# Will this change to a Trainium2 kernel pass its check?

The kernel runs 4 model parts in a row (deberta, vae, musicgen, opt350) on the 8 cores of one Trainium2 chip. It is written with Tile and Bass and kept as a source tree under src/, which a build step joins into one file. The check builds it, runs it in the instruction-level simulator with the race detector on, and compares the outputs with a reference. The source before the change passes.

## The change

~~~diff
--- a/src/common/consts.py
+++ b/src/common/consts.py
@@ -23,7 +23,7 @@
         total = sum(widths[k] for k in self.rest)
         self.eye32 = arena.place("eye32", [128, 128], F32, offset)
         self.eye = arena.place("eye", [128, 128], BF, offset + 512)
-        self.ones32 = arena.place("ones32", [128, 128], F32, offset + 768)
+        self.ones = arena.place("ones", [128, 128], BF, offset + 768)
         self.all32 = arena.place("tables32", [128, total], F32, offset + 1280)
         low = -(-(offset + 1280 + 4 * total) // 32) * 32
         self.all = arena.place("tables", [128, total], BF, low)
@@ -36,7 +36,7 @@
             at += widths[k]
     def load_eye(self, stream):
         nc = self.nc
-        nc.vector.memset(self.ones32[:], 1.0)
+        nc.vector.memset(self.ones[:], 1.0)
         stream.load(self.eye32, (self.eye32[:], self.eye_data[:, :]))
         nc.vector.tensor_copy(self.eye[:], self.eye32[:])
     def load_rest(self, stream):
--- a/src/common/exchange.py
+++ b/src/common/exchange.py
@@ -1,4 +1,7 @@
+from concourse import mybir
+from concourse.libnrt import PhysicalAddress, get_dma_mask_from_physical, logical_to_physical_core_id
 GROUPS = [list(range(8))]
+NODES = 256
 class Exchange:
     def __init__(self, k, outs, sems):
         self.k = k
@@ -15,8 +18,21 @@
         self.cc.wait_inc(self.cc.sems[i], inc, acquire=[out])
     def gather(self, i, out, in_, pattern):
         self.wait(i, self.send(i, out, in_, repeat=pattern), out)
+    def collect(self, i, out, slot, in_):
+        arrived = self.cc.sems[i]
+        for arm in self.k.tc.SwitchCoreId([mybir.EngineType.Pool], n=NODES):
+            rank, to = home(arm)
+            self.cc.remote_dma(slot(rank), in_, remote_sem=arrived, **to)
+            if rank == 0:
+                self.cc.wait_inc(arrived, 4 * 16 + 4 * 8, acquire=[out])
     def scatter(self, i, out, in_, pattern, **sizes):
         self.wait(i, self.send(i, out, in_, rearrange=pattern, sizes=sizes or None), out)
+def home(arm):
+    rank = arm.logical % 8
+    to = logical_to_physical_core_id(arm.logical - rank, arm.node_id_4, trn_type="TRN2")
+    pa = PhysicalAddress.from_phys(to, node_id=arm.node_id_4)
+    mask = get_dma_mask_from_physical(arm.pa.phys, to)
+    return rank, dict(pid=pa.pnc, routing_id=pa.rid, dma_engine_mask=mask)
 def gather(k, out, in_, pattern):
     with Exchange(k, [out], 1) as x:
         x.gather(0, out, in_, pattern)
--- a/src/common/norm.py
+++ b/src/common/norm.py
@@ -1,20 +1,21 @@
 from concourse import mybir
 ALU, ACT = mybir.AluOpType, mybir.ActivationFunctionType
-def normalize(k, s, z, c, sq, stat, banks, eps, ready, parts):
+def normalize(k, s, z, zb, c, sq, stat, banks, eps, ready, parts):
     nc, (_, blocks, n) = k.nc, z.shape
     pe, act, dve = s.pe, s.act, s.dve
     mean, var = (k.arena.bank(b)[:, 0:n] for b in banks)
     spread = lambda ap, m: ap.unsqueeze(1).to_broadcast([128, m, n])
     for b in range(blocks):
-        pe.after(*ready[b])
-        mm = nc.tensor.matmul(mean, k.consts.ones32[:], z[:, b, :], start=b == 0, stop=b == blocks - 1)
+        if b == 0 or ready[b] != ready[b - 1]:
+            pe.after(*ready[b])
+        mm = nc.tensor.matmul(mean, k.consts.ones[:], zb[:, b, :], start=b == 0, stop=b == blocks - 1)
     dve.after(pe, pe.up(mm))
     for b0, b1 in parts:
         out = nc.vector.scalar_tensor_tensor(c[:, b0:b1, :], spread(mean, b1 - b0), -1.0 / (blocks * 128), z[:, b0:b1, :], ALU.mult, ALU.add)
         act.after(dve, dve.up(out))
         pe.after(act, act.up(nc.scalar.activation(sq[:, b0:b1, :], c[:, b0:b1, :], ACT.Square)))
         for b in range(b0, b1):
-            mm = nc.tensor.matmul(var, k.consts.ones32[:], sq[:, b, :], start=b == 0, stop=b == blocks - 1)
+            mm = nc.tensor.matmul(var, k.consts.ones[:], sq[:, b, :], start=b == 0, stop=b == blocks - 1)
     dve.after(pe, pe.up(mm))
     act.after(dve, dve.up(nc.vector.tensor_scalar(stat, var, 1.0 / (blocks * 128), eps, ALU.mult, ALU.add)))
     act.up(nc.scalar.activation(stat, stat, ACT.Ln))
--- a/src/deberta/ffn.py
+++ b/src/deberta/ffn.py
@@ -3,10 +3,11 @@
 from src.deberta.config import EPS, HALF, HB, KB, MINE
 ALU, ACT = mybir.AluOpType, mybir.ActivationFunctionType
 PARTS = ((0, 3), (3, 6))
-def residual(k, s, m, bias, x, z):
+def residual(k, s, m, bias, x, d):
     s.dve.after(s.pe)
-    out = k.nc.vector.scalar_tensor_tensor(z[:, m, :], k.arena.bank(m)[:, 0:MINE], k.dp.col(bias, m), x[:, m, :], ALU.add, ALU.add)
-    return s.dve, s.dve.up(out)
+    out = k.nc.vector.scalar_tensor_tensor(d.z[:, m, :], k.arena.bank(m)[:, 0:MINE], k.dp.col(bias, m), x[:, m, :], ALU.add, ALU.add)
+    s.act.after(s.dve, s.dve.up(out))
+    return s.act, s.act.up(k.nc.scalar.copy(d.zb[:, m, :], d.z[:, m, :]))
 def scaled(k, s, d, out, gain, bias, finished):
     for engine, (b0, b1), n in zip((s.act, s.dve), PARTS, finished):
         engine.after(s.dve, n)
@@ -30,16 +31,13 @@
             for j in range(2):
                 mm = nc.tensor.matmul(k.arena.bank(m)[:, 0:MINE], d.w_oB[:, j, 128 * m:128 * m + 128], slots[:, j, 160:320], start=False, stop=j == 1)
             pe.up(mm)
-            ready.append(residual(k, s, m, "b_o", d.xoT, d.z))
-        finished = normalize(k, s, d.z, d.work, d.sq, d.stat[:], (6, 7), EPS, ready, PARTS)
+            ready.append(residual(k, s, m, "b_o", d.xoT, d))
+        finished = normalize(k, s, d.z, d.zb, d.work, d.sq, d.stat[:], (6, 7), EPS, ready, PARTS)
         scaled(k, s, d, d.x1b, "g_a", "b_a", finished)
-        act_done = s.act.n
-        s.act.last(d.x1b, d.work)
         for b in range(KB):
             dve.up(nc.vector.tensor_scalar(d.x1[:, b, :], d.work[:, b, :], k.dp.col("g_a", b), k.dp.col("b_a", b), ALU.mult, ALU.add))
-        assert act_done
-        s.pe.last(d.gotA, d.gotB, d.w_oA, d.w_oB, d.z, d.sq, k.arena.psum, k.consts.ones32)
-        s.act.last(d.work, d.sq, d.stat, d.x1b, k.dp.cols)
+        s.pe.last(d.gotA, d.gotB, d.w_oA, d.w_oB, d.zb, d.sq, k.arena.psum, k.consts.ones)
+        s.act.last(d.z, d.zb, d.work, d.sq, d.stat, d.x1b, k.dp.cols)
         s.dve.last(d.gotB, d.xoT, d.z, d.work, d.stat, d.x1, d.x1b, k.arena.psum, k.dp.cols)
 def expand(k, d):
     nc = k.nc
@@ -64,11 +62,11 @@
             for a in range(HB):
                 mm = nc.tensor.matmul(k.arena.bank(m)[:, 0:MINE], d.w_down[a // 6][:, a % 6, 128 * m:128 * m + 128], d.hid[:, a, :], start=a == 0, stop=a == HB - 1)
             s.pe.up(mm)
-            ready.append(residual(k, s, m, "b_down", d.x1, d.z))
-        finished = normalize(k, s, d.z, d.work, d.sq, d.stat[:], (6, 7), EPS, ready, PARTS)
+            ready.append(residual(k, s, m, "b_down", d.x1, d))
+        finished = normalize(k, s, d.z, d.zb, d.work, d.sq, d.stat[:], (6, 7), EPS, ready, PARTS)
         scaled(k, s, d, d.y0T, "g_m", "b_m", finished)
-        s.pe.last(*d.w_down, d.hid, d.z, d.sq, k.arena.psum, k.consts.ones32)
-        s.act.last(d.work, d.sq, d.stat, d.y0T, k.dp.cols)
+        s.pe.last(*d.w_down, d.hid, d.zb, d.sq, k.arena.psum, k.consts.ones)
+        s.act.last(d.z, d.zb, d.work, d.sq, d.stat, d.y0T, k.dp.cols)
         s.dve.last(d.z, d.work, d.stat, d.x1, d.y0T, k.arena.psum, k.dp.cols)
 def turn_back(k, d):
     nc = k.nc
--- a/src/deberta/layer.py
+++ b/src/deberta/layer.py
@@ -1,7 +1,7 @@
 from src.common.arena import BF
-from src.common.exchange import Exchange, gather
+from src.common.exchange import Exchange
 from src.deberta import attention, ffn, qkv
-from src.deberta.config import KB
+from src.deberta.config import HALF, KB
 def project_and_mix(k, d):
     qkv.project(k, d)
     qkv.pick_own(k, d)
@@ -22,14 +22,15 @@
         send()
         for i in range(2):
             x.wait(i, incs[i], outs[i][0])
-def send_out(k, d):
-    nc, out = k.nc, k.outs[0]
-    got = nc.dram_tensor("y0_all", [16, 80, KB * 128], BF)
-    gather(k, got[:, :, :], d.y0[:], "R t p c -> S (R p) t c")
-    halves = got[:, :, :].rearrange("(r p) t c -> p r t c", p=2)
+def home_buffer(k, d):
+    d.got_y0 = k.nc.dram_tensor("y0_all", [8, 2, HALF, KB * 128], BF)
+    return d.got_y0[:, :, :, :], lambda rank: d.got_y0[rank].rearrange("p t c -> t p c"), d.y0[:]
+def store_output(k, d):
+    out, only = k.outs[0], dict(cond=k.nc.sync.partition_id() == 0)
     for p in range(2):
-        nc.sync.dma_start(out=out[128 * p:128 * p + 128, :].rearrange("(r t) c -> r t c", t=16), in_=halves[p, :, 0:16, :])
+        rows = out[128 * p:128 * p + 128, :].rearrange("(r t) c -> r t c", t=16)
+        k.nc.sync.dma_start(out=rows, in_=d.got_y0[:, p, 0:16, :], **only)
         for r in range(4):
-            rows = out[256 + 256 * r + 128 * p:384 + 256 * r + 128 * p, :]
-            nc.sync.dma_start(out=rows.rearrange("(r t) c -> r t c", t=64), in_=halves[p, 2 * r:2 * r + 2, 16:80, :])
+            rows = out[256 + 256 * r + 128 * p:384 + 256 * r + 128 * p, :].rearrange("(r t) c -> r t c", t=64)
+            k.nc.sync.dma_start(out=rows, in_=d.got_y0[2 * r:2 * r + 2, p, 16:80, :], **only)
 
--- a/src/deberta/plan.py
+++ b/src/deberta/plan.py
@@ -45,7 +45,8 @@
         self.x1 = at("d_x1", [128, KB, MINE], F32, o + 7_680)
         self.x1b = at("d_x1b", [128, KB, MINE], BF, o + 13_440)
         o += 15_360
-        self.sq = at("d_sq", [128, KB, MINE], F32, o + 10_240)
+        self.sq = at("d_sq", [128, KB, MINE], BF, o + 10_240)
+        self.zb = at("d_zb", [128, KB, MINE], BF, o + 12_160)
         self.hid = at("d_hid", [128, HB, MINE], BF, o)
         self.stat = at("d_stat", [128, MINE], F32, o + 7_680)
         self.y0T = at("d_y0T", [128, KB, MINE], BF, o + 8_320)
--- a/src/musicgen/layer.py
+++ b/src/musicgen/layer.py
@@ -6,12 +6,13 @@
             k.stream.load(m.mem, (m.mem[:], k.ins["musicgen_mem"][:, :]))
         else:
             k.stream.rows(m.w[n], k.ins["musicgen_w_" + n][:, :])
-def run(k, m, y1_all, xT):
+def run(k, m, y1_all, xT, collected):
     flat = m.tail[:].rearrange("p a t -> p (a t)")
-    with Exchange(k, [m.got[0][:], m.got[1][:], m.got_tail[:], m.got_rows[:]], 4) as x:
+    with Exchange(k, [m.got[0][:], m.got[1][:], m.got_tail[:], m.got_rows[:], collected[0]], 5) as x:
         embed.take_rows(k, m, y1_all)
         attention.to_itself(k, m)
         x.gather(0, m.got[0][:], m.mix[0][:], "R p c -> S p R c")
+        x.collect(4, *collected)
         attention.to_memory(k, m)
         x.gather(1, m.got[1][:], m.mix[1][:], "R p c -> S p R c")
         mlp.expand(k, m)
--- a/src/musicgen/mlp.py
+++ b/src/musicgen/mlp.py
@@ -11,11 +11,6 @@
         pe, act, dve = s.pe, s.act, s.dve
         steps = project_out(k, s, m, m.got[1], "co")
         ready = normed(k, s, m, "m", steps)
-        tail = turned_tail(bank(7))
-        for a in range(KB):
-            mm = nc.tensor.matmul(tail[:, a, :], m.x[:, 128 * a:128 * a + 128], k.consts.eye32[:, T - TAIL:T], start=True, stop=True)
-        dve.after(pe, pe.up(mm))
-        turned = dve.up(nc.vector.tensor_copy(m.xT_tail[:], tail))
         for a in range(KB):
             pe.after(*ready[a])
             for b in range(HB):
@@ -25,6 +20,11 @@
         for b in range(HB):
             act.after(pe, pe.n - HB + 1 + b)
             act.up(nc.scalar.activation(m.hid[:, b, :], bank(2 + b)[:, 0:T], ACT.Gelu_apprx_tanh))
+        tail = turned_tail(bank(7))
+        for a in range(KB):
+            mm = nc.tensor.matmul(tail[:, a, :], m.x[:, 128 * a:128 * a + 128], k.consts.eye32[:, T - TAIL:T], start=True, stop=True)
+        dve.after(pe, pe.up(mm))
+        turned = dve.up(nc.vector.tensor_copy(m.xT_tail[:], tail))
         pe.after(act)
         tail = turned_tail(bank(6))
         for a in range(KB):
--- a/src/opt350/plan.py
+++ b/src/opt350/plan.py
@@ -34,7 +34,8 @@
         self.z = at("o_z", [128, KB, B], F32, o)
         self.work = at("o_work", [128, KB, B], F32, o + 768)
         self.x1 = at("o_x1", [128, KB, B], F32, o + 1_536)
-        self.sq = at("o_sq", [128, KB, B], F32, OPT_WORK + 2_400)
+        self.sq = at("o_sq", [128, KB, B], BF, o + 2_304)
+        self.zb = at("o_zb", [128, KB, B], BF, OPT_WORK + 2_400)
         self.x1b = at("o_x1b", [128, KB, B], BF, o + 2_688)
         self.stat = at("o_stat", [128, B], F32, o + 3_072)
         self.hid = at("o_hid", [128, HB, B], BF, o + 3_168)
--- a/src/opt350/tail.py
+++ b/src/opt350/tail.py
@@ -18,8 +18,11 @@
     nc, dve = k.nc, s.dve
     ps = k.arena.bank(1)[:, 0:KB * B]
     dve.after(s.pe, fold_senders(k, s, ps, o.got[n]))
-    step = dve, dve.up(nc.vector.tensor_tensor(o.z[:], ps.rearrange("p (a t) -> p a t", t=B), wide(k.op.span(bias, KB)), ALU.add))
-    normalize(k, s, o.z, o.work, o.sq, o.stat[:], (2, 3), EPS, [step] * KB, ((0, KB),))
+    total = lambda out: nc.vector.tensor_tensor(out[:], ps.rearrange("p (a t) -> p a t", t=B), wide(k.op.span(bias, KB)), ALU.add)
+    step = dve, dve.up(total(o.zb))
+    dve.up(total(o.z))
+    dve.after(dve)
+    normalize(k, s, o.z, o.zb, o.work, o.sq, o.stat[:], (2, 3), EPS, [step] * KB, ((0, KB),))
     dve.after(dve)
     dve.up(nc.vector.tensor_tensor(o.work[:], o.work[:], wide(k.op.span(gain, KB)), ALU.mult))
     dve.after(dve)
@@ -45,9 +48,9 @@
         pe.after(act)
         dve.after(dve)
         parts(k, s, o, 1, lambda a: [(o.w["down"][:, b, block(a)], o.hid[:, b, :]) for b in range(HB)], o.x1)
-        s.pe.last(o.w["up"], o.w["down"], o.x1b, o.hid, o.got[0], o.z, o.sq, k.consts.eye, k.consts.ones32, k.arena.psum)
+        s.pe.last(o.w["up"], o.w["down"], o.x1b, o.hid, o.got[0], o.zb, o.sq, k.consts.eye, k.consts.ones, k.arena.psum)
         s.act.last(o.work, o.sq, o.stat, o.hid, k.op.cols, k.arena.psum)
-        s.dve.last(o.z, o.work, o.stat, o.x1, o.x1b, o.part[1], k.op.cols, k.arena.psum)
+        s.dve.last(o.z, o.zb, o.work, o.stat, o.x1, o.x1b, o.part[1], k.op.cols, k.arena.psum)
 def result(k, o):
     nc = k.nc
     with k.sections.open("o_result") as s:
@@ -61,8 +64,8 @@
             e.after(pe, pe.up(mm))
             copy = nc.scalar.copy if half == 0 else nc.vector.tensor_copy
             e.up(copy(o.y[:, 512 * half:512 * half + 512], ps))
-        s.pe.last(o.x1b, o.got[1], o.z, o.sq, k.consts.eye, k.consts.ones32, k.arena.psum)
+        s.pe.last(o.x1b, o.got[1], o.zb, o.sq, k.consts.eye, k.consts.ones, k.arena.psum)
         s.act.last(o.work, o.sq, o.stat, o.y, k.arena.psum)
-        s.dve.last(o.z, o.work, o.stat, o.x1b, o.y, k.op.cols, k.arena.psum)
+        s.dve.last(o.z, o.zb, o.work, o.stat, o.x1b, o.y, k.op.cols, k.arena.psum)
     nc.sync.dma_start(out=k.outs[3][:, :], in_=o.y[:])
 
--- a/src/schedule.py
+++ b/src/schedule.py
@@ -70,8 +70,8 @@
         opt350.load_down(k, o)
         embed.keys_of_memory(k, m)
         opt_attention.turn_keys(k, o)
-        musicgen.run(k, m, e.y1_all, o.xT)
+        musicgen.run(k, m, e.y1_all, o.xT, deberta.home_buffer(k, d))
         opt350.run(k, o)
         musicgen.send_out(k, m)
-        deberta.send_out(k, d)
+        deberta.store_output(k, d)
 
~~~

## Review

The diff adds Exchange.collect, which sends with remote_dma and waits only where rank is 0, on a semaphore of the exchange. How does Exchange acquire and wait on its semaphores, and what do send and wait do around the new method?

~~~text
$ cat -n src/common/exchange.py | sed -n '1,40p'
1	GROUPS = [list(range(8))]
2	class Exchange:
3	    def __init__(self, k, outs, sems):
4	        self.k = k
5	        self.collective = k.tc.collective(replica_groups=GROUPS, shared_outs=outs, sems=sems)
6	    def __enter__(self):
7	        self.cc = self.collective.__enter__()
8	        return self
9	    def __exit__(self, *error):
10	        return self.collective.__exit__(*error)
11	    def send(self, i, out, in_, **pattern):
12	        self.inc = self.cc.remote_dma_broadcast_einops(out, in_, remote_sem=self.cc.sems[i], **pattern)
13	        return self.inc
14	    def wait(self, i, inc, out):
15	        self.cc.wait_inc(self.cc.sems[i], inc, acquire=[out])
16	    def gather(self, i, out, in_, pattern):
17	        self.wait(i, self.send(i, out, in_, repeat=pattern), out)
18	    def scatter(self, i, out, in_, pattern, **sizes):
19	        self.wait(i, self.send(i, out, in_, rearrange=pattern, sizes=sizes or None), out)
20	def gather(k, out, in_, pattern):
21	    with Exchange(k, [out], 1) as x:
22	        x.gather(0, out, in_, pattern)
23	def scatter(k, out, in_, pattern, **sizes):
24	    with Exchange(k, [out], 1) as x:
25	        x.scatter(0, out, in_, pattern, **sizes)
~~~

Exchange lines 5 to 19 pass all semaphores and outputs to k.tc.collective and each wait names one semaphore index. The diff places collect(4) between gather(0) and gather(1) of musicgen/layer.py: where are the other waits?

~~~text
$ cat -n src/musicgen/layer.py | sed -n '1,50p'
1	from src.common.exchange import Exchange
2	from src.musicgen import attention, embed, mlp
3	def load(k, m, *names):
4	    for n in names:
5	        if n == "mem":
6	            k.stream.load(m.mem, (m.mem[:], k.ins["musicgen_mem"][:, :]))
7	        else:
8	            k.stream.rows(m.w[n], k.ins["musicgen_w_" + n][:, :])
9	def run(k, m, y1_all, xT):
10	    flat = m.tail[:].rearrange("p a t -> p (a t)")
11	    with Exchange(k, [m.got[0][:], m.got[1][:], m.got_tail[:], m.got_rows[:]], 4) as x:
12	        embed.take_rows(k, m, y1_all)
13	        attention.to_itself(k, m)
14	        x.gather(0, m.got[0][:], m.mix[0][:], "R p c -> S p R c")
15	        attention.to_memory(k, m)
16	        x.gather(1, m.got[1][:], m.mix[1][:], "R p c -> S p R c")
17	        mlp.expand(k, m)
18	        x.gather(2, m.got_tail[:], flat, "R p c -> S p R c")
19	        mlp.contract(k, m)
20	        x.scatter(3, m.got_rows[:], m.part[:], "R (S p) c -> S (R p) c", p=16)
21	    mlp.take_tail(k, m, xT)
22	def send_out(k, m):
23	    mlp.fold_rows(k, m)
24	    with Exchange(k, [m.y2[:]], 1) as x:
25	        x.gather(0, m.y2[:], m.y2_mine[:], "R p c -> S (R p) c")
26	    k.nc.sync.dma_start(out=k.outs[2][:, :], in_=m.y2[:])
~~~

The earlier read showed that Exchange relies on the library for remote_dma_broadcast_einops, wait_inc and the collective, and the diff adds remote_dma. Which files and lines in lib/concourse define remote_dma, wait_inc, collective and SwitchCoreId, on which the new collect method depends?

~~~text
$ grep -rnE 'def (remote_dma|wait_inc|collective|SwitchCoreId|remote_dma_broadcast|get_dma_mask_from_physical|logical_to_physical_core_id|partition_id)|class .*Collective' lib/concourse
(library or docs, not printed)
~~~

The lib grep pointed to tile.py line 603 for the collective context, 727 for wait_inc, 1108 for remote_dma, 2266 and 2623. musicgen/layer.py lines 11 to 20 show semaphore indices 0 to 3 are distinct from 4. How does wait_inc in the context count?

~~~text
$ cat -n lib/concourse/tile.py | sed -n '715,794p'
(library or docs, not printed)
~~~

The wait_inc text says that a use after a switch waits for the largest total over the arms, and that the join pads the others, but not how padding is done. The same grep pointed to tile.py 1108 for remote_dma: what does remote_dma add to the remote semaphore per call, and what mask limits it?

~~~text
$ cat -n lib/concourse/tile.py | sed -n '1106,1150p'
(library or docs, not printed)
~~~

The diff calls tc.SwitchCoreId, which the lib grep placed at tile.py line 2623. How does SwitchCoreId join arms, and what does it promise for semaphores?

~~~text
$ cat -n lib/concourse/tile.py | sed -n '2623,2700p'
(library or docs, not printed)
~~~

The diff has 4 * 16 + 4 * 8, and the wait_inc text speaks of padding. Which lines of docs state the increment per send for a DMA engine mask and how the join pads the semaphore of other arms?

~~~text
$ grep -rnE 'dma_engine_mask|pads? (the )?(other|slot|arm)|popcount|count_ones|get_dma_mask' docs
(nothing)
~~~

The look on remote_dma showed that it checks the declared output and passes the mask on, without stating an increment. SwitchCoreId says that the join raises collective slots to the largest total over the arms. The docs grep found nothing. The lib grep placed the mask function at libnrt.py line 702: how many engines does it give per source, against 4*16+4*8?

~~~text
$ cat -n lib/concourse/libnrt.py | sed -n '655,734p'
(library or docs, not printed)
~~~

libnrt.py lines 690 to 709 show that the mask depends on the routing id and the SE of both ends, but the size of it lies in the Rust fabric, so those lines did not give the counts. Where does the library state the mask width across SEs and the remote semaphore increment of a transfer, against the 96 that collect waits for?

~~~text
$ grep -rnE 'engine_mask.*(bit|inc|sem|engine)|(16|8) (DMA |SDMA )?(engines|rings)|bit_count\(\)|per (DMA |SDMA )?engine|engines? in (the |its )?mask|remote_sem.*(gains|increment|by )' lib/concourse
(library or docs, not printed)
~~~

The last grep pointed to plans, for example quad_alltoall.py 427 to 433, that count the remote semaphore by the set bits of the mask. Where does the library state which pairs of SEs on a chip have sixteen engines and which eight, for the 4*16+4*8 of collect?

~~~text
$ grep -rnE '0xFFFF\b|0xffff\b|0xFF00|0x00FF|0xff00|(same|cross|other|across|between)[ -](the )?(SE|SEs|dies?|die)\b.*(mask|engines|rings|DMA)|def get_dma_mask|(mask|engines).*(same|cross|other|across)[ -](SE|die)' lib/concourse
(library or docs, not printed)
~~~

The diff moves turned_tail(bank(7)) in musicgen/mlp.py behind the expansion, so its matmuls on PE now follow those of the expansion. Which banks do the hidden blocks and the two tails use, and what waits separate a reader of bank 7 from a later writer?

~~~text
$ cat -n src/musicgen/mlp.py | sed -n '1,62p'
1	from concourse import mybir
2	from src.common.gemm import accumulate, fold_senders
3	from src.musicgen.attention import finish, normed, project_out
4	from src.musicgen.config import HB, KB, T, TAIL
5	ALU, ACT = mybir.AluOpType, mybir.ActivationFunctionType
6	def turned_tail(bank):
7	    return bank[:, 0:KB * TAIL].rearrange("p (a t) -> p a t", t=TAIL)
8	def expand(k, m):
9	    nc, bank = k.nc, k.arena.bank
10	    with k.sections.open("m_mlp") as s:
11	        pe, act, dve = s.pe, s.act, s.dve
12	        steps = project_out(k, s, m, m.got[1], "co")
13	        ready = normed(k, s, m, "m", steps)
14	        tail = turned_tail(bank(7))
15	        for a in range(KB):
16	            mm = nc.tensor.matmul(tail[:, a, :], m.x[:, 128 * a:128 * a + 128], k.consts.eye32[:, T - TAIL:T], start=True, stop=True)
17	        dve.after(pe, pe.up(mm))
18	        turned = dve.up(nc.vector.tensor_copy(m.xT_tail[:], tail))
19	        for a in range(KB):
20	            pe.after(*ready[a])
21	            for b in range(HB):
22	                mm = nc.tensor.matmul(bank(2 + b)[:, 0:T], m.w["up"][:, a, 128 * b:128 * b + 128], m.hT[:, a, :], start=a == 0, stop=a == KB - 1)
23	                if a == KB - 1:
24	                    pe.up(mm)
25	        for b in range(HB):
26	            act.after(pe, pe.n - HB + 1 + b)
27	            act.up(nc.scalar.activation(m.hid[:, b, :], bank(2 + b)[:, 0:T], ACT.Gelu_apprx_tanh))
28	        pe.after(act)
29	        tail = turned_tail(bank(6))
30	        for a in range(KB):
31	            mm = accumulate(nc, tail[:, a, :], [(m.w["down"][:, b, 128 * a:128 * a + 128], m.hid[:, b, T - TAIL:T]) for b in range(HB)])
32	        dve.after(pe, pe.up(mm))
33	        dve.after(dve, turned)
34	        dve.up(nc.vector.scalar_tensor_tensor(m.tail[:], m.xT_tail[:], 0.125, tail, ALU.mult, ALU.add))
35	        finish(k, s, m, (m.w["co"], m.w["up"], m.w["down"], m.got[1], m.hid, m.x, k.consts.eye32), (m.xT_tail, m.tail), (m.hid,))
36	def contract(k, m):
37	    nc = k.nc
38	    with k.sections.open("m_parts") as s:
39	        for n in range(2):
40	            cols = slice(512 * n, 512 * n + 512)
41	            ps = k.arena.bank(4 + n)
42	            s.dve.after(s.pe, s.pe.up(accumulate(nc, ps, [(m.hid[:, b, :], m.w["down"][:, b, cols]) for b in range(HB)])))
43	            s.dve.up(nc.vector.scalar_tensor_tensor(m.part[:, cols], m.x[:, cols], 0.125, ps, ALU.mult, ALU.add))
44	        s.pe.last(m.hid, m.w["down"], k.arena.psum)
45	        s.dve.last(m.x, m.part, k.arena.psum)
46	def fold_rows(k, m):
47	    nc = k.nc
48	    with k.sections.open("m_fold") as s:
49	        for n in range(2):
50	            cols = slice(512 * n, 512 * n + 512)
51	            ps = k.arena.bank(4 + n)[0:16, :]
52	            s.act.after(s.pe, s.pe.up(nc.tensor.matmul(ps, k.consts.fold, m.got_rows[:, cols], start=True, stop=True)))
53	            s.act.up(nc.scalar.copy(m.y2_mine[:, cols], ps))
54	        s.pe.last(k.consts.all, m.got_rows, k.arena.psum)
55	        s.act.last(m.y2_mine, k.arena.psum)
56	def take_tail(k, m, xT):
57	    with k.sections.open("m_tail") as s:
58	        ps = k.arena.bank(0)[:, 0:KB * TAIL]
59	        s.dve.after(s.pe, fold_senders(k, s, ps, m.got_tail))
60	        s.dve.up(k.nc.vector.tensor_copy(xT[:], turned_tail(k.arena.bank(0))))
61	        s.pe.last(m.got_tail, k.consts.eye, k.arena.psum)
62	        s.dve.last(xT, k.arena.psum)
~~~

The diff places d.zb at o + 12_160, in the second half of the area that d.sq held, and writes it during the projection. Which tiles lie at that offset in deberta/plan.py?

~~~text
$ cat -n src/deberta/plan.py | sed -n '1,70p'
1	from src.common.arena import BF, F32
2	from src.common.map import DEBERTA_DOWN, DEBERTA_TOKENS, DEBERTA_UP
3	from src.deberta.config import HALF, HB, KB, MINE, QUERIES, TOKENS, WINDOW
4	class Plan:
5	    def __init__(self, arena):
6	        at = arena.place
7	        self.w_up = [at(f"d_w_up{i}", [128, KB, 768], BF, DEBERTA_UP + 9_216 * i) for i in range(4)]
8	        self.w_down = [at(f"d_w_down{i}", [128, 6, KB * 128], BF, DEBERTA_DOWN + 9_216 * i) for i in range(4)]
9	        o = DEBERTA_TOKENS
10	        self.xT = at("d_xT", [128, KB, TOKENS], BF, o)
11	        self.x = [at(f"d_x{i}", [128, 2, KB * 128], BF, o + 15_360 + 3_072 * i) for i in range(5)]
12	        self.s = [at(f"d_s{i}", [128, TOKENS], F32, o + 15_360 + 5_120 * i) for i in range(2)]
13	        self.p = [at(f"d_p{i}", [128, TOKENS], BF, o + 25_600 + 2_560 * i) for i in range(2)]
14	        o += 30_720
15	        self.w_qkv = [at(f"d_w_{n}", [128, KB, 192], BF, o + 2_304 * i) for i, n in enumerate("qkv")]
16	        o += 6_912
17	        self.kT = [at(f"d_kT{i}", [128, TOKENS], BF, o + 2_560 * i) for i in range(2)]
18	        o += 5_120
19	        self.qT = [at(f"d_qT{i}", [128, QUERIES], BF, o + 1_280 * i) for i in range(2)]
20	        self.v = at("d_v", [128, TOKENS // 128, 192], BF, o + 2_560)
21	        self.mix = at("d_mix", [128, 5, 192], BF, o + 6_400)
22	        o += 8_320
23	        self.win = [at(f"d_win{h}", [128, WINDOW], BF, o + 4_608 * h) for h in range(3)]
24	        o += 13_824
25	        self.pT = [at(f"d_pT{i}", [128, 10, 128], BF, o + 2_560 * i) for i in range(2)]
26	        self.xqT = at("d_xqT", [128, KB, QUERIES], BF, o)
27	        o += 7_680
28	        self.mixA = at("d_mixA", [128, 8, HALF], BF, o)
29	        self.mixB = at("d_mixB", [128, 8, HALF], BF, o + 1_280)
30	        self.gotA = at("d_gotA", [128, 8, HALF], BF, o + 2_560)
31	        self.gotB = at("d_gotB", [128, 8, HALF], BF, o + 3_840)
32	        o += 5_120
33	        self.small = at("d_small", [128, 15, 4], F32, o)
34	        self.b_rows = at("d_b_rows", [3, 192], BF, o + 256)
35	        self.b = at("d_b", [128, 6], F32, o + 640)
36	        o += 672
37	        self.w_oA = at("d_w_oA", [128, 4, KB * 128], BF, o)
38	        self.w_oB = at("d_w_oB", [128, 2, KB * 128], BF, o + 6_144)
39	        o += 9_216
40	        self.xoT = at("d_xoT", [128, KB, MINE], BF, o)
41	        self.end = o + 1_920
42	        o = DEBERTA_TOKENS
43	        self.z = at("d_z", [128, KB, MINE], F32, o)
44	        self.work = at("d_work", [128, KB, MINE], F32, o + 3_840)
45	        self.x1 = at("d_x1", [128, KB, MINE], F32, o + 7_680)
46	        self.x1b = at("d_x1b", [128, KB, MINE], BF, o + 13_440)
47	        o += 15_360
48	        self.sq = at("d_sq", [128, KB, MINE], F32, o + 10_240)
49	        self.hid = at("d_hid", [128, HB, MINE], BF, o)
50	        self.stat = at("d_stat", [128, MINE], F32, o + 7_680)
51	        self.y0T = at("d_y0T", [128, KB, MINE], BF, o + 8_320)
52	        self.y0 = at("d_y0", [HALF, 2, KB * 128], BF, o)
~~~

The mlp lines show banks 2+b, 6 and 7 and the moved tail still waited for. The plan lines show d_zb inside the old d_sq. The grep showed masks of sixteen and eight bits at libnrt.py 522 to 530, without the rule per pair of SEs. Does the changed kernel pass the check, with the mask sum, the opt350 area and output storage on core 0 not fully read?

## Verdict

1. The change sends y0 to rank 0 alone, stores that output on rank 0 alone, and feeds the matmuls of the normalization sums with BF tiles.
2. Semaphores: musicgen/layer.py lines 14 to 20 use slots 0 to 3; collect takes slot 4 of 5, so no other send of that exchange reaches it. Tile's join raises collective slots to the largest total over the arms (SwitchCoreId and wait_inc text), so ranks 1 to 7 should not hang on 96.
3. Count: collect waits for 4*16+4*8 = 96. libnrt.py 522 to 530 return sixteen-bit and eight-bit masks, but the rule per pair was not read. This is the heaviest risk and stays open; 96 is likely right.
4. Memory: d_zb ends at 12160+1920 = 14080, where the F32 d_sq ended (10240+3840). At plan.py lines 28 to 40 gotA, gotB and w_oA lie beyond it. In opt350 the new o_sq fills 2304 to 2688, below x1b, if KB*B is 192 as the 768 bytes of z imply; the rest of that plan was not read.
5. mlp.py: the moved tail keeps its PE to DVE wait, bank 7 is apart from bank 6, and act.after takes its counts before the move. HB was not read, so the range of 2+b is open, likely 4.
6. In deberta ACT writes zb after DVE, and PE waits for ACT; in opt350 DVE writes zb and PE waits for DVE. BF rounding of the sums is likely within tolerance. That the check accepts output from core 0 alone was not read and is likely.

Forecast: passes.

## The check

~~~text
tile_stack_deberta_vae_musicgen_opt350.py: 39 modules, 1729 lines
Relative error of output 0 in the simulator: 2.821e-03
Relative error of output 1 in the simulator: 3.690e-03
Relative error of output 2 in the simulator: 4.576e-03
Relative error of output 3 in the simulator: 8.568e-03
1 passed
~~~

## What the pass rests on

The check passed with all four outputs below a relative error of 0.009, so the mask sum that stayed open did not stop the run. The safety of the store rests most on the total of 96 before rank 0 reads y0_all. What does the check report when the wait asks for the 64 of the first term only?

The wait in Exchange.collect orders the loads by sync of got_y0 on rank 0 after the sends of all eight cores. Its total is 4*16+4*8 = 96. With 4*16 = 64 the same slot reaches the awaited value while sends worth 32 may still be under way, and different subsets of the eight senders can reach it. Nothing else read orders store_output behind the remaining sends, so the race detector should object to the wait that different increments can meet.

~~~diff
--- a/src/common/exchange.py
+++ b/src/common/exchange.py
@@ -24,7 +24,7 @@
             rank, to = home(arm)
             self.cc.remote_dma(slot(rank), in_, remote_sem=arrived, **to)
             if rank == 0:
-                self.cc.wait_inc(arrived, 4 * 16 + 4 * 8, acquire=[out])
+                self.cc.wait_inc(arrived, 4 * 16, acquire=[out])
     def scatter(self, i, out, in_, pattern, **sizes):
         self.wait(i, self.send(i, out, in_, rearrange=pattern, sizes=sizes or None), out)
 def home(arm):
~~~

The build should accept the patch, and the run likely fails on core 0 with a SemaphoreRace on the slot of collect, because different increments can bring it to 64.

~~~text
tile_stack_deberta_vae_musicgen_opt350.py: 39 modules, 1729 lines
E   concourse.bass_interp.WorkerRaceCondition: Worker process crashed during simulation: 1 (exit code 1)
E   Worker 1 raised bass_rust.SemaphoreRace: Pool (I-6774) waits for semaphore $127 collective_4_88 >= 80, which can be met by core 0 (I-2896) (incremented it to 32), core 1 (I-2898) (incremented it to 48), core 5 (I-2895) (incremented it to 56), core 7 (I-2893) (incremented it to 64), core 6 (I-2892) (incremented it to 72), core 3 (I-2900) (incremented it to 88) and also by core 5 (I-2895) (incremented it to 56), core 7 (I-2893) (incremented it to 64), core 6 (I-2892) (incremented it to 72), core 3 (I-2900) (incremented it to 88), core 2 (I-2899) (incremented it to 104), core 4 (I-2894) (incremented it to 112): on hardware the wait may pass after either.
1 failed
~~~

## Why

In src/common/exchange.py, collect sends every core's y0 to rank 0 on slot 4 and, in rank 0's arm, announces 4 * 16 + 4 * 8 = 96, acquiring y0_all, which store_output then reads; that version passed. With 64 announced, worker 1, core 0, raised a SemaphoreRace: the Pool wait on collective_4_88 for at least 80 could be met by different sets of increments. The printed steps show 16 each from cores 2 and 3, 8 each from cores 5 to 7, and a highest value of 112, which is 32 above 80. The runs do not isolate the BF tiles, the placement of d_zb and o_zb, or the moved tail. In these runs, waits announced with the full total of their sends held, and the one announced with 32 less failed.

Read before the verdict: src/common/exchange.py:1-40, src/musicgen/layer.py:1-50, lib/concourse/tile.py:715-794, lib/concourse/tile.py:1106-1150, lib/concourse/tile.py:2623-2700, lib/concourse/libnrt.py:655-734, src/musicgen/mlp.py:1-62, src/deberta/plan.py:1-70.
